# Will this change to a Trainium2 kernel pass its check?

The kernel runs 3 model parts in a row (aimv2, helium, llama1b) on the 8 cores of one Trainium2 chip. It is written with Tile and Bass and kept as a source tree under src/, which a build step joins into one file. The check builds it, runs it in the instruction-level simulator with the race detector on, and compares the outputs with a reference. The source before the change passes.

## The change

~~~diff
--- a/src/aimv2/loads.py
+++ b/src/aimv2/loads.py
@@ -1,31 +1,28 @@
-from src.aimv2.config import KT, TILES
+from src.aimv2.config import TILES
+from src.common import gains
 from src.common.types import P, ds
 def load_entry(k, p):
-    ins = k.ins
-    x = ins["aimv2_x"]
-    rows = [(f"x{t}", p.x[t], p.x[t][:], x[t * P : (t + 1) * P, :]) for t in range(TILES)]
-    gains = [
-        ("gains", k.gains.raw, k.gains.raw[0:8, :], ins["aimv2_g_a"][:].rearrange("(k p) -> k p", p=P)),
-        ("gains", k.gains.raw, k.gains.raw[8:16, :], ins["aimv2_g_m"][:].rearrange("(k p) -> k p", p=P)),
-        ("gains", k.gains.raw, k.gains.raw[16:32, :], ins["helium_g_a"][:].rearrange("(k p) -> k p", p=P)),
-        ("gains", k.gains.raw, k.gains.raw[32:48, :], ins["llama1b_g_a"][:].rearrange("(k p) -> k p", p=P)),
-    ]
+    ins, x = k.ins, k.ins["aimv2_x"]
+    rows = [(p.x[t], p.x[t][:], x[t * P : (t + 1) * P, :]) for t in range(TILES)]
+    first = gains.loads(k, k.gains.first, gains.FIRST)
     projections = []
     for part, w in enumerate((p.w1a, p.w1b)):
         for i, name in enumerate(("aimv2_w_q", "aimv2_w_k", "aimv2_w_v")):
             src = ins[name][part * 512 : part * 512 + 512, :].rearrange("(k p) c -> p k c", p=P)
-            projections.append(("w1", w, w[:, :, i, :], src))
-    k.stream.load("load_entry", rows[:1] + gains + rows[1:] + projections)
+            projections.append((w, w[:, :, i, :], src))
+    k.stream.load("load_entry", rows + first, ("sync", "scalar"))
+    k.stream.load("load_qkv", projections)
 def load_rest(k, p):
     ins = k.ins
     own = ins["aimv2_x"][:, ds(k.pid * P, P)].rearrange("(t p) c -> p t c", p=P)
     k.nc.sync.dma_start(p.xs[:], own)
     down = ins["aimv2_w_down"]
     k.stream.load("load_mlp", [
-        ("wo", p.wo, p.wo[:], ins["aimv2_w_o"][:, :].rearrange("(k p) c -> p k c", p=P)),
-        ("wg", p.wg, p.wg[:], ins["aimv2_w_gate"][:, :].rearrange("(k p) c -> p k c", p=P)),
-        ("wu", p.wu, p.wu[:], ins["aimv2_w_up"][:, :].rearrange("(k p) c -> p k c", p=P)),
-        ("wd", p.wd, p.wd[:, 0:2, :], down[0 : 2 * P, :].rearrange("(k p) c -> p k c", p=P)),
-        ("wd", p.wd, p.wd[0:96, 2, :], down[2 * P :, :]),
+        (p.wo, p.wo[:], ins["aimv2_w_o"][:, :].rearrange("(k p) c -> p k c", p=P)),
+        (p.wg, p.wg[:], ins["aimv2_w_gate"][:, :].rearrange("(k p) c -> p k c", p=P)),
+        (p.wu, p.wu[:], ins["aimv2_w_up"][:, :].rearrange("(k p) c -> p k c", p=P)),
+        (p.wd, p.wd[:, 0:2, :], down[0 : 2 * P, :].rearrange("(k p) c -> p k c", p=P)),
+        (p.wd, p.wd[0:96, 2, :], down[2 * P :, :]),
+        *gains.loads(k, k.gains.second, gains.SECOND),
     ])
 
--- a/src/aimv2/mlp_up.py
+++ b/src/aimv2/mlp_up.py
@@ -5,7 +5,7 @@
 GATE, UP, TURN = (4, 6), (5, 7), (0, 1)
 def gains(k, p, lane, w, tiles):
     for i in tiles:
-        g = k.consts.gains[:, GAIN_M + i : GAIN_M + i + 1]
+        g = k.consts.gains1[:, GAIN_M + i : GAIN_M + i + 1]
         if lane is k.act:
             n = lane.add(k.nc.scalar.activation(w[:, i, :], w[:, i, :], ACT.Copy, scale=g))
         else:
--- a/src/aimv2/qkv.py
+++ b/src/aimv2/qkv.py
@@ -6,7 +6,8 @@
     values = v[:].rearrange("p (t c) -> p t c", t=TILES)
     for i in range(KT):
         w = (p.w1a, p.w1b)[i // 4][:, i % 4, :, :]
-        gain = k.consts.gains[:, i : i + 1]
+        k.take(dve, "gains1")
+        gain = k.consts.gains1[:, i : i + 1]
         n = dve.add(nc.vector.tensor_scalar(w, w, gain, None, ALU.mult))
         pe.wait(n)
         one = dict(start=i == 0, stop=i == KT - 1)
--- a/src/common/consts.py
+++ b/src/common/consts.py
@@ -14,7 +14,8 @@
     "zeros": ([P, P], BF16),
     "identf": ([P, P], F32),
     "exponent": ([P, 4], F32),
-    "gains": ([P, 48], F32),
+    "gains1": ([P, 16], F32),
+    "gains2": ([P, 32], F32),
 }
 class Consts:
     def __init__(self, arena_, touched):
--- a/src/common/gains.py
+++ b/src/common/gains.py
@@ -1,14 +1,25 @@
 from src.common.arena import wide
 from src.common.types import BF16, P
-ROWS = 48
+FIRST = (("aimv2_g_a", 8), ("aimv2_g_m", 8))
+SECOND = (("helium_g_a", 16), ("llama1b_g_a", 16))
 class Gains:
     def __init__(self, arena_, at, end):
-        self.raw, self.end = arena_.place("gain_rows", [ROWS, P], BF16, at, end)
-def turn(k, number):
-    nc, raw, bank = k.nc, k.gains.raw, k.bank[number]
-    n = k.pe.add(nc.tensor.transpose(wide(bank)[:, 0:ROWS], raw[:], k.consts.ident[0:ROWS, 0:ROWS]))
+        self.first, at = arena_.place("gain_rows1", [16, P], BF16, at, end)
+        self.second, self.end = arena_.place("gain_rows2", [32, P], BF16, at, end)
+def loads(k, raw, inputs):
+    out, row = [], 0
+    for name, n in inputs:
+        out.append((raw, raw[row : row + n, :], k.ins[name][:].rearrange("(k p) -> k p", p=P)))
+        row += n
+    return out
+def turn(k, number, which):
+    nc, bank, columns = k.nc, k.bank[number], getattr(k.consts, f"gains{which}")
+    raw = (k.gains.first, k.gains.second)[which - 1]
+    rows = raw.shape[0]
+    k.take(k.pe, number)
+    n = k.pe.add(nc.tensor.transpose(wide(bank)[:, 0:rows], raw[:], k.consts.ident[0:rows, 0:rows]))
     k.pe.over(raw)
     k.dve.wait(n)
-    k.dve.add(nc.vector.tensor_copy(k.consts.gains[:], wide(bank)[:, 0:ROWS]))
+    k.give(k.dve.add(nc.vector.tensor_copy(columns[:], wide(bank)[:, 0:rows])), number, f"gains{which}")
     k.dve.over(bank)
 
--- a/src/common/stream.py
+++ b/src/common/stream.py
@@ -3,17 +3,14 @@
     def __init__(self, tc):
         self.tc, self.nc = tc, tc.nc
         self.ring = [tc.alloc_semaphore(f"load{i}") for i in range(RING)]
-        self.count = [0] * RING
-        self.next, self.at = 0, {}
-    def load(self, name, loads):
-        done = {}
+        self.next = 0
+    def load(self, name, loads, queues=("sync",)):
+        done, count = {}, {}
         with self.tc.tile_critical(name=name, done=done):
-            for key, tensor, dst, src in loads:
+            for j, (tensor, dst, src) in enumerate(loads):
                 i = self.next % RING
                 self.next += 1
-                self.count[i] += 16
-                self.nc.sync.dma_start(dst, src).then_inc(self.ring[i], 16)
-                seen = sum(16 for s, _ in done if s is self.ring[i])
-                done.setdefault((self.ring[i], seen + 16), []).append(tensor[:])
-                self.at.setdefault(key, []).append(i)
+                count[i] = count.get(i, 0) + 16
+                getattr(self.nc, queues[j % len(queues)]).dma_start(dst, src).then_inc(self.ring[i], 16)
+                done.setdefault((self.ring[i], count[i]), []).append(tensor[:])
 
--- a/src/helium/config.py
+++ b/src/helium/config.py
@@ -6,7 +6,7 @@
 COLUMNS = 512
 EPS = 1e-06
 SCALE = 0.088388348
-GAIN = 16
+GAIN = 0
 STAT = 1
 def z_tile(a, t):
     return a.zR[t], a.zR[t][:]
--- a/src/helium/loads.py
+++ b/src/helium/loads.py
@@ -6,9 +6,9 @@
     for w, first in ((b.wqkv, 0), (b.wtwin, 1024)):
         for c, n, name in ((0, HEADS * P, "helium_w_q"), (HEADS * P, P, "helium_w_k"), (HEADS * P + P, P, "helium_w_v")):
             src = ins[name][first : first + 1024, :].rearrange("(k p) c -> p k c", p=P)
-            loads.append(("wqkv", w, w[:, :, c : c + n], src))
+            loads.append((w, w[:, :, c : c + n], src))
     for raw, name in ((b.cosn, "helium_cos"), (b.sinn, "helium_sin")):
-        loads.append(("tables", raw, raw[:], ins[name][:, :].rearrange("(t p) c -> p t c", p=P)))
-    loads.append(("wo", b.wo, b.wo[:], ins["helium_w_o"][:, :].rearrange("(k p) c -> p k c", p=P)))
+        loads.append((raw, raw[:], ins[name][:, :].rearrange("(t p) c -> p t c", p=P)))
+    loads.append((b.wo, b.wo[:], ins["helium_w_o"][:, :].rearrange("(k p) c -> p k c", p=P)))
     k.stream.load("load_helium", loads)
 
--- a/src/helium/weights.py
+++ b/src/helium/weights.py
@@ -2,7 +2,8 @@
 from src.helium.config import GAIN
 def add_up(k, b, tiles):
     for i in tiles:
-        low, high = (k.consts.gains[:, GAIN + j : GAIN + j + 1] for j in (i, i + 8))
+        low, high = (k.consts.gains2[:, GAIN + j : GAIN + j + 1] for j in (i, i + 8))
+        k.take(k.act, "gains2")
         n = k.act.add(k.nc.scalar.activation(b.wtwin[:, i, :], b.wtwin[:, i, :], ACT.Copy, scale=high))
         k.dve.wait(n)
         b.at["added", i] = k.dve.add(k.nc.vector.scalar_tensor_tensor(
--- a/src/llama1b/config.py
+++ b/src/llama1b/config.py
@@ -8,6 +8,6 @@
 OUT = 256
 EPS = 1e-06
 SCALE = 0.125
-GAIN = 32
+GAIN = 16
 STAT = 2
 
--- a/src/llama1b/enter.py
+++ b/src/llama1b/enter.py
@@ -17,7 +17,7 @@
     k.exchange.gather(c.xR[:], c.xs[:], "R p j c -> S p R j c")
 def gain(k, c):
     x = c.xR[:].rearrange("p r j c -> p (r j) c")
-    columns = k.consts.gains[:, GAIN : GAIN + KT].unsqueeze(2).to_broadcast([P, KT, SEQS])
+    columns = k.consts.gains2[:, GAIN : GAIN + KT].unsqueeze(2).to_broadcast([P, KT, SEQS])
     c.at["gained"] = k.dve.add(k.nc.vector.tensor_tensor(c.xg[:], x, columns, ALU.mult))
     k.dve.over(c.xg)
     c.at["squared"] = k.dve.add(k.nc.vector.tensor_tensor(c.sq[:], x, x, ALU.mult))
--- a/src/llama1b/loads.py
+++ b/src/llama1b/loads.py
@@ -4,17 +4,17 @@
     def source(name):
         return k.ins[name][:, 0, :, :].rearrange("b (p t) e -> p b t e", p=P)
     k.stream.load("load_cache", [
-        ("kc", c.kc, c.kc[:], source("llama1b_k_past")),
-        ("vc", c.vc, c.vc[:], source("llama1b_v_past")),
+        (c.kc, c.kc[:], source("llama1b_k_past")),
+        (c.vc, c.vc[:], source("llama1b_v_past")),
     ])
 def load_weights(k, c):
     ins, loads = k.ins, []
     for first, n, name in ((0, HEADS * HEAD, "q"), (HEADS * HEAD, HEAD, "k"), ((HEADS + 1) * HEAD, HEAD, "v")):
         src = ins[f"llama1b_w_{name}"][:, :].rearrange("(k p) c -> p k c", p=P)
         for w, tiles in ((c.wqkv[0], slice(0, FIRST)), (c.wqkv[1], slice(FIRST, KT))):
-            loads.append(("wqkv", w, w[:, :, first : first + n], src[:, tiles, :]))
+            loads.append((w, w[:, :, first : first + n], src[:, tiles, :]))
     for raw, name in ((c.cosn, "cos"), (c.sinn, "sin")):
-        loads.append(("tables", raw, raw[:], ins[f"llama1b_{name}"][0:1, :].to_broadcast([SEQS, 32])))
-    loads.append(("wo", c.wo, c.wo[:], ins["llama1b_w_o"][:, :].rearrange("(k p) c -> p k c", p=P)))
+        loads.append((raw, raw[:], ins[f"llama1b_{name}"][0:1, :].to_broadcast([SEQS, 32])))
+    loads.append((c.wo, c.wo[:], ins["llama1b_w_o"][:, :].rearrange("(k p) c -> p k c", p=P)))
     k.stream.load("load_llama1b", loads)
 
--- a/src/schedule.py
+++ b/src/schedule.py
@@ -43,8 +43,8 @@
     return [
         (consts.first,),
         (a_loads.load_entry, a),
-        (gains.turn, 7),
         (a_norm.run, a),
+        (gains.turn, 7, 1),
         (a_loads.load_rest, a),
         (consts.rest,),
         (a_qkv.run, a),
@@ -67,6 +67,7 @@
         (o, a, t3), (o_send, a, t3), (o, a, t0), (o_send, a, t0),
         (a_up.squares, a, t2), (sums, a, t2), (roots, a, t2),
         (u, a, t2, 0), (turn, a, t1), (u, a, t2, 1), (act, a, t2), (down, a, t1), (a_down.send, a, t1),
+        (gains.turn, 1, 2),
         (h_weights.add_up, b, range(4)),
         (a_up.squares, a, t3), (sums, a, t3), (roots, a, t3),
         (u, a, t3, 0), (turn, a, t2), (u, a, t3, 1), (act, a, t3), (down, a, t2), (a_down.send, a, t2),
~~~

## Review

The diff splits the gain tile into gains1 and gains2 and adds calls to k.take in gains.turn, qkv and weights, and to k.give in gains.turn. Starting from those names: where are take, give, over and the gains tiles defined, and which lines of src use them?

~~~text
$ grep -rnE 'def (take|give|over|wait|add|place|turn|touched)\b|\.take\(|\.give\(|gains' src
src/aimv2/project.py:7:    k.take(k.pe, t)
src/aimv2/project.py:15:    k.give(k.act.add(nc.scalar.copy(p.x1f[t][:], out)), t)
src/aimv2/fold.py:8:    k.take(k.pe, BANK)
src/aimv2/fold.py:13:    k.give(n, BANK)
src/aimv2/fold.py:20:    k.take(k.pe, BANK)
src/aimv2/fold.py:25:    k.give(k.act.add(nc.scalar.copy(p.yn[t][:], out)), BANK)
src/aimv2/attention.py:9:    k.take(k.pe, t)
src/aimv2/attention.py:16:    k.give(n, t)
src/aimv2/attention.py:24:    k.take(k.pe, number)
src/aimv2/attention.py:31:    k.give(n, number)
src/aimv2/attention.py:36:    k.take(k.pe, number)
src/aimv2/attention.py:41:    k.give(k.act.add(nc.scalar.copy(p.mixs[t][:], bank[:, 0:P])), number)
src/aimv2/mlp_down.py:10:        k.take(k.pe, BANKS[g])
src/aimv2/mlp_down.py:18:        k.give(n, BANKS[g])
src/aimv2/mlp_up.py:6:def gains(k, p, lane, w, tiles):
src/aimv2/mlp_up.py:8:        g = k.consts.gains[:, GAIN_M + i : GAIN_M + i + 1]
src/aimv2/mlp_up.py:23:        k.take(k.pe, GATE[i], UP[i])
src/aimv2/mlp_up.py:34:    k.take(k.pe, number)
src/aimv2/mlp_up.py:43:    n = k.give(k.dve.add(norms.add_eps(nc.vector, p.mean[t][:], bank[:, 0:1], 4 * EPS)), number)
src/aimv2/mlp_up.py:54:    k.take(k.act, ("tanh", i))
src/aimv2/mlp_up.py:58:    k.take(k.dve, ("gate", i), ("hid", i))
src/aimv2/mlp_up.py:61:    k.give(n, GATE[i], ("tanh", i))
src/aimv2/mlp_up.py:65:    p.at["hidden", t] = k.give(n, UP[i], ("gate", i))
src/aimv2/mlp_up.py:67:def turn(k, p, t):
src/aimv2/mlp_up.py:71:    k.take(k.pe, TURN[i])
src/aimv2/mlp_up.py:74:    k.give(n, ("hid", i))
src/aimv2/mlp_up.py:78:    p.at["turned", t] = k.give(k.act.add(nc.scalar.copy(p.hidT[t][0:96, 2, :], out[0:96, 2, :])), TURN[i])
src/aimv2/loads.py:7:    gains = [
src/aimv2/loads.py:8:        ("gains", k.gains.raw, k.gains.raw[0:8, :], ins["aimv2_g_a"][:].rearrange("(k p) -> k p", p=P)),
src/aimv2/loads.py:9:        ("gains", k.gains.raw, k.gains.raw[8:16, :], ins["aimv2_g_m"][:].rearrange("(k p) -> k p", p=P)),
src/aimv2/loads.py:10:        ("gains", k.gains.raw, k.gains.raw[16:32, :], ins["helium_g_a"][:].rearrange("(k p) -> k p", p=P)),
src/aimv2/loads.py:11:        ("gains", k.gains.raw, k.gains.raw[32:48, :], ins["llama1b_g_a"][:].rearrange("(k p) -> k p", p=P)),
src/aimv2/loads.py:18:    k.stream.load("load_entry", rows[:1] + gains + rows[1:] + projections)
src/aimv2/qkv.py:9:        gain = k.consts.gains[:, i : i + 1]
src/schedule.py:11:from src.common import arena, consts, exchange, gains
src/schedule.py:36:        k.gains = gains.Gains(k.arena, k.consts.end, arena.CONSTS_END)
src/schedule.py:46:        (gains.turn, 7),
src/schedule.py:61:        (a_up.gains, a, k.dve, a.wg, range(8)), (a_up.gains, a, k.dve, a.wu, range(4)), (a_up.gains, a, k.act, a.wu, range(4, 8)),
src/common/arena.py:25:    def place(self, name, shape, dtype, at, end=SLAB):
src/common/gains.py:7:def turn(k, number):
(99 lines in all)
~~~

The listing showed the users of take and give in src/aimv2 but was cut at 40 of 99 lines, so the definitions of both stay unseen; gains.Gains is called at src/schedule.py:36, and the old turn, defined at src/common/gains.py:7, is a step at line 46. In what order do src/schedule.py's steps put consts.first, the loads, the turn and a_norm?

~~~text
$ cat -n src/schedule.py | sed -n '1,80p'
1	from contextlib import ExitStack
2	from src.aimv2 import attention as a_att
3	from src.aimv2 import fold as a_fold
4	from src.aimv2 import loads as a_loads
5	from src.aimv2 import mlp_down as a_down
6	from src.aimv2 import mlp_up as a_up
7	from src.aimv2 import norm as a_norm
8	from src.aimv2 import plan as a_plan
9	from src.aimv2 import project as a_project
10	from src.aimv2 import qkv as a_qkv
11	from src.common import arena, consts, exchange, gains
12	from src.common.core import Core
13	from src.common.play import play
14	from src.helium import attention as h_att
15	from src.helium import loads as h_loads
16	from src.helium import norm as h_norm
17	from src.helium import plan as h_plan
18	from src.helium import project as h_project
19	from src.helium import qkv as h_qkv
20	from src.helium import weights as h_weights
21	from src.llama1b import cache as l_cache
22	from src.llama1b import enter as l_enter
23	from src.llama1b import loads as l_loads
24	from src.llama1b import mix as l_mix
25	from src.llama1b import plan as l_plan
26	from src.llama1b import project as l_project
27	from src.llama1b import qkv as l_qkv
28	from src.llama1b import scores as l_scores
29	def run(tc, ins, outs):
30	    with ExitStack() as stack:
31	        k = Core(tc, ins, outs, stack)
32	        k.pid = k.nc.sync.partition_id()
33	        a = a_plan.Plan(k.arena)
34	        b = h_plan.Plan(k.arena, a.receive_end)
35	        c = l_plan.Plan(k.arena, b.work_end, b.receive_end)
36	        k.gains = gains.Gains(k.arena, k.consts.end, arena.CONSTS_END)
37	        k.own_slot = (k.nc.vector.partition_id() % 4) * 2
38	        with exchange.opened(tc, a.received + b.received + c.received, 32) as k.exchange, tc.manual_schedule():
39	            play(k, "enter", enter(k, a))
40	            play(k, "aimv2", aimv2(k, a, b, c))
41	            play(k, "helium", helium(k, a, b, c))
42	def enter(k, a):
43	    return [
44	        (consts.first,),
45	        (a_loads.load_entry, a),
46	        (gains.turn, 7),
47	        (a_norm.run, a),
48	        (a_loads.load_rest, a),
49	        (consts.rest,),
50	        (a_qkv.run, a),
51	    ]
52	def aimv2(k, a, b, c):
53	    t1, t2, t3, t0 = 1, 2, 3, 0
54	    s, w, m, m_send = a_att.scores, a_att.weights, a_att.mix, a_att.send
55	    o, o_send = a_project.run, a_project.send
56	    steps = [
57	        (s, a, t1), (s, a, t2), (w, a, t1), (s, a, t3), (w, a, t2), (m, a, t1), (m_send, a, t1),
58	        (s, a, t0), (w, a, t3), (m, a, t2), (m_send, a, t2), (w, a, t0),
59	        (o, a, t1), (o_send, a, t1), (m, a, t3), (m_send, a, t3), (o, a, t2), (o_send, a, t2), (m, a, t0), (m_send, a, t0),
60	        (h_loads.load_all, b),
61	        (a_up.gains, a, k.dve, a.wg, range(8)), (a_up.gains, a, k.dve, a.wu, range(4)), (a_up.gains, a, k.act, a.wu, range(4, 8)),
62	        (a_up.squares, a, t1),
63	    ]
64	    u, sums, roots, act, turn, down = a_up.products, a_up.sums, a_up.roots, a_up.activate, a_up.turn, a_down.run
65	    steps += [
66	        (u, a, t1, 0), (u, a, t1, 1), (sums, a, t1), (roots, a, t1), (act, a, t1),
67	        (o, a, t3), (o_send, a, t3), (o, a, t0), (o_send, a, t0),
68	        (a_up.squares, a, t2), (sums, a, t2), (roots, a, t2),
69	        (u, a, t2, 0), (turn, a, t1), (u, a, t2, 1), (act, a, t2), (down, a, t1), (a_down.send, a, t1),
70	        (h_weights.add_up, b, range(4)),
71	        (a_up.squares, a, t3), (sums, a, t3), (roots, a, t3),
72	        (u, a, t3, 0), (turn, a, t2), (u, a, t3, 1), (act, a, t3), (down, a, t2), (a_down.send, a, t2),
73	        (h_weights.add_up, b, range(4, 8)), (h_weights.angles, b),
74	        (a_fold.run, a, t1), (a_fold.send, a, t1), (a_fold.rows, a, t1), (a_fold.send_rows, a, t1),
75	        (l_loads.load_cache, c), (l_loads.load_weights, c),
76	        (a_up.squares, a, t0), (sums, a, t0), (roots, a, t0),
77	        (turn, a, t3), (down, a, t3), (a_down.send, a, t3),
78	        (a_fold.run, a, t2), (a_fold.send, a, t2), (a_fold.rows, a, t2), (a_fold.send_rows, a, t2),
79	    ]
80	    return steps
~~~

The first listing gave arena.place at src/common/arena.py:25 and the schedule line Gains(k.arena, k.consts.end, arena.CONSTS_END). Continuing from those names: where is CONSTS_END set, and where do take, give, over, wait and stream live outside src/aimv2?

~~~text
$ grep -rnE 'CONSTS_END|def (take|give|over|wait|add|play|load|touched|wide)\b|Lane\(|\.end\b|RING|Stream\(|tile_critical|stream\.at|stream\.count' src
src/schedule.py:36:        k.gains = gains.Gains(k.arena, k.consts.end, arena.CONSTS_END)
src/common/arena.py:15:CONSTS, CONSTS_END = 132 * K, 136 * K
src/common/arena.py:38:def wide(bank):
src/common/gains.py:6:        self.raw, self.end = arena_.place("gain_rows", [ROWS, P], BF16, at, end)
src/common/core.py:12:        self.stream = Stream(tc)
src/common/core.py:15:    def take(self, lane, *names):
src/common/core.py:17:    def give(self, mark, *names):
src/common/stream.py:1:RING = 24
src/common/stream.py:5:        self.ring = [tc.alloc_semaphore(f"load{i}") for i in range(RING)]
src/common/stream.py:6:        self.count = [0] * RING
src/common/stream.py:8:    def load(self, name, loads):
src/common/stream.py:10:        with self.tc.tile_critical(name=name, done=done):
src/common/stream.py:12:                i = self.next % RING
src/common/lanes.py:14:    def add(self, inst):
src/common/lanes.py:18:    def wait(self, *marks):
src/common/lanes.py:22:    def over(self, *tensors):
src/common/lanes.py:29:        self.pe = Lane(tc, nc.tensor, "pe")
src/common/lanes.py:30:        self.act = Lane(tc, nc.scalar, "act")
src/common/lanes.py:31:        self.dve = Lane(tc, nc.vector, "dve")
src/common/lanes.py:32:        self.pool = Lane(tc, nc.gpsimd, "pool")
src/common/lanes.py:41:        with self.tc.tile_critical(name=name, done=done):
src/common/consts.py:21:        self.tensors, self.end = arena_.lay(PLACES, arena.CONSTS, arena.CONSTS_END)
src/common/play.py:2:def play(k, name, steps):
src/build.py:158:def load(name):
~~~

The schedule puts gains.turn(7) at line 46 before a_norm.run; the grep for CONSTS_END gave take and give in src/common/core.py:15-17, lanes.py:14-41, play.py:2, and CONSTS 132*K to 136*K in arena.py:15. Continuing there: what does the body of core.py hold?

~~~text
$ grep -rnE '^.*(marks|free|over|done|tensors|bank|self\.).*$' src/common/core.py
8:        self.nc, self.ins, self.outs = tc.nc, ins, outs
9:        self.arena = Arena(tc.nc, stack)
10:        self.bank = self.arena.bank
11:        self.consts = Consts(self.arena, self.touched)
12:        self.stream = Stream(tc)
13:        self.exchange = None
14:        self.held = {}
16:        lane.wait(*(self.held.get(name) for name in names))
19:            self.held[name] = mark
~~~

Lane.add, wait and over stand at src/common/lanes.py:14-22 by the grep for CONSTS_END. What do those methods do, does wait skip marks, what does over record, and how does Lanes close the critical section at line 41 that play opens?

~~~text
$ cat -n src/common/lanes.py | sed -n '1,60p'
1	from contextlib import contextmanager
2	from dataclasses import dataclass
3	@dataclass(frozen=True)
4	class Mark:
5	    lane: "Lane"
6	    section: int
7	    n: int
8	class Lane:
9	    def __init__(self, tc, engine, name):
10	        self.engine, self.sem = engine, tc.alloc_semaphore(name)
11	        self.n, self.section, self.done = 0, 0, None
12	    def begin(self, section, done):
13	        self.n, self.section, self.done = 0, section, done
14	    def add(self, inst):
15	        inst.then_inc(self.sem, 1)
16	        self.n += 1
17	        return Mark(self, self.section, self.n)
18	    def wait(self, *marks):
19	        for m in marks:
20	            if m is not None and m.section == self.section:
21	                self.engine.wait_ge(m.lane.sem, m.n)
22	    def over(self, *tensors):
23	        self.done.setdefault((self.sem, self.n), []).extend(t[:] for t in tensors)
24	class Lanes:
25	    def __init__(self, tc):
26	        nc = tc.nc
27	        self.tc, self.sections = tc, 0
28	        self.touched = {}
29	        self.pe = Lane(tc, nc.tensor, "pe")
30	        self.act = Lane(tc, nc.scalar, "act")
31	        self.dve = Lane(tc, nc.vector, "dve")
32	        self.pool = Lane(tc, nc.gpsimd, "pool")
33	        self.all = (self.pe, self.act, self.dve, self.pool)
34	    @contextmanager
35	    def section(self, name):
36	        self.sections += 1
37	        self.touched.clear()
38	        done = {}
39	        for lane in self.all:
40	            lane.begin(self.sections, done)
41	        with self.tc.tile_critical(name=name, done=done):
42	            yield
43	            for lane in self.all:
44	                if lane.n:
45	                    lane.over(*self.touched.values())
~~~

The schedule hands its steps to play, defined at src/common/play.py:2 in the grep for CONSTS_END, and the diff adds a second gains.turn step. What does play do with steps such as loads that open their own critical section, and when does it flush?

~~~text
$ cat -n src/common/play.py | sed -n '1,40p'
1	OUTSIDE = ("send", "store", "load")
2	def play(k, name, steps):
3	    inside, count = [], 0
4	    def flush():
5	        nonlocal count
6	        if inside:
7	            with k.section(f"{name}{count}"):
8	                for fn, *args in inside:
9	                    fn(k, *args)
10	            inside.clear()
11	            count += 1
12	    for step in steps:
13	        if step[0].__name__.split("__")[-1].startswith(OUTSIDE):
14	            flush()
15	            step[0](k, *step[1:])
16	        else:
17	            inside.append(step)
18	    flush()
~~~

play.py:12-18 flushes at steps whose names start with send, store or load; lanes.py:18-21 skips marks of other sections, so takes across sections add no wait. Hazards open: constants space, banks 7 and 1, ring reuse, the scalar queue. Which lines of src/aimv2 name or index a bank, and does src/aimv2/norm.py touch bank 7?

~~~text
$ grep -rnE 'bank|BANKS?\b|TURN|\.over\(|number' src/aimv2
src/aimv2/norm.py:11:        lane.add(copy(p.hT[:, :, t * P : (t + 1) * P], wide(k.bank[t])[:].rearrange("p (k c) -> p k c", k=KT)))
src/aimv2/norm.py:12:        lane.over(k.bank[t], p.hT)
src/aimv2/norm.py:18:        pool.over(p.ssq[t])
src/aimv2/norm.py:21:        dve.over(p.x[t], p.r[t])
src/aimv2/norm.py:23:        out = wide(k.bank[t])[:].rearrange("p (k c) -> p k c", k=KT)
src/aimv2/norm.py:25:        pe.over(p.h[t])
src/aimv2/project.py:5:    nc, bank = k.nc, k.bank[t]
src/aimv2/project.py:6:    out = bank[:, 0:P]
src/aimv2/project.py:10:    k.pe.over(p.wo, p.mixR[t], p.xs)
src/aimv2/project.py:13:    k.dve.over(p.x1s[t])
src/aimv2/project.py:16:    k.act.over(bank, p.x1f[t])
src/aimv2/fold.py:4:BANK = 2
src/aimv2/fold.py:6:    nc, bank = k.nc, k.bank[BANK]
src/aimv2/fold.py:7:    out = bank[:, 0:P]
src/aimv2/fold.py:8:    k.take(k.pe, BANK)
src/aimv2/fold.py:10:    k.pe.over(p.dnR[t])
src/aimv2/fold.py:13:    k.give(n, BANK)
src/aimv2/fold.py:14:    k.dve.over(bank, p.x1f[t], p.ys[t])
src/aimv2/fold.py:18:    nc, bank = k.nc, k.bank[BANK]
src/aimv2/fold.py:19:    out = wide(bank)[:, 0:P]
src/aimv2/fold.py:20:    k.take(k.pe, BANK)
src/aimv2/fold.py:23:    k.pe.over(p.ys[t])
src/aimv2/fold.py:25:    k.give(k.act.add(nc.scalar.copy(p.yn[t][:], out)), BANK)
src/aimv2/fold.py:26:    k.act.over(bank, p.yn[t])
src/aimv2/attention.py:5:TURN = (4, 7)
src/aimv2/attention.py:8:    nc, bank = k.nc, k.bank[t]
src/aimv2/attention.py:10:    n = k.pe.add(nc.tensor.matmul(bank[:], p.qT[:, t * P : (t + 1) * P], p.kT[:], start=True, stop=True))
src/aimv2/attention.py:11:    k.pe.over(p.qT, p.kT)
src/aimv2/attention.py:13:    n = k.dve.add(softmax.negated_max(nc, p.nmax[t][:], bank[:]))
src/aimv2/attention.py:15:    p.at["powered", t] = n = k.act.add(softmax.exponents(nc, p.P[t][:], bank[:], p.nmax[t][:], p.rsum[t][:]))
src/aimv2/attention.py:17:    k.act.over(bank, p.nmax[t], p.P[t], p.rsum[t])
src/aimv2/attention.py:19:    nc, number = k.nc, TURN[turn_of(t) % 2]
src/aimv2/attention.py:20:    bank = k.bank[number]
src/aimv2/attention.py:23:    k.dve.over(p.rsum[t], p.rinv[t])
src/aimv2/attention.py:24:    k.take(k.pe, number)
src/aimv2/attention.py:26:    out = wide(bank)[:, 0:512].rearrange("p (j c) -> p j c", j=TILES)
src/aimv2/attention.py:28:    k.pe.over(p.P[t])
src/aimv2/attention.py:31:    k.give(n, number)
src/aimv2/attention.py:32:    k.dve.over(bank, p.PT[t])
src/aimv2/attention.py:34:    nc, number = k.nc, MIX[turn_of(t) % 2]
(85 lines in all)
~~~

src/aimv2/norm.py:11-23 indexes banks by t, and the printed lines show no bank 7 there, though the list was cut at 40 of 85. The diff adds a second gain_rows tile to the space after consts.end. Which sizes do the PLACES of src/common/consts.py have, and how do place and lay in src/common/arena.py advance and limit the offset?

~~~text
$ grep -rnE '": \(\[|arena_\.|touched|\bat\b|itemsize|assert|raise|CONSTS|K = |def (place|lay|wide)|return|alloc' src/common
src/common/arena.py:4:K = 1024
src/common/arena.py:15:CONSTS, CONSTS_END = 132 * K, 136 * K
src/common/arena.py:17:assert RECEIVE_END <= SLAB
src/common/arena.py:25:    def place(self, name, shape, dtype, at, end=SLAB):
src/common/arena.py:29:        assert at % 64 == 0 and at + size <= end, (name, at, size, end)
src/common/arena.py:30:        tensor = self.nc.alloc_sbuf_tensor_at(name, list(shape), dtype, offset=self.base + at)
src/common/arena.py:31:        self.used[name] = (at, at + size)
src/common/arena.py:32:        return tensor, -(-(at + size) // 64) * 64
src/common/arena.py:33:    def lay(self, places, at, end, prefix=""):
src/common/arena.py:36:            out[name], at = self.place(prefix + name, shape, dtype, at, end)
src/common/arena.py:37:        return out, at
src/common/arena.py:38:def wide(bank):
src/common/arena.py:39:    return bank.bitcast(BF16)
src/common/gains.py:5:    def __init__(self, arena_, at, end):
src/common/gains.py:6:        self.raw, self.end = arena_.place("gain_rows", [ROWS, P], BF16, at, end)
src/common/core.py:11:        self.consts = Consts(self.arena, self.touched)
src/common/core.py:20:        return mark
src/common/stream.py:5:        self.ring = [tc.alloc_semaphore(f"load{i}") for i in range(RING)]
src/common/stream.py:7:        self.next, self.at = 0, {}
src/common/stream.py:18:                self.at.setdefault(key, []).append(i)
src/common/lanes.py:10:        self.engine, self.sem = engine, tc.alloc_semaphore(name)
src/common/lanes.py:17:        return Mark(self, self.section, self.n)
src/common/lanes.py:28:        self.touched = {}
src/common/lanes.py:37:        self.touched.clear()
src/common/lanes.py:45:                    lane.over(*self.touched.values())
src/common/consts.py:6:    "ident": ([P, P], BF16),
src/common/consts.py:7:    "ones": ([P, P], BF16),
src/common/consts.py:8:    "causal": ([P, P], BF16),
src/common/consts.py:9:    "swap": ([P, P], BF16),
src/common/consts.py:10:    "pick": ([P, 16], BF16),
src/common/consts.py:11:    "own_key": ([64, 16], BF16),
src/common/consts.py:12:    "upper": ([64, P], BF16),
src/common/consts.py:13:    "stat": ([P, 4], BF16),
src/common/consts.py:14:    "zeros": ([P, P], BF16),
src/common/consts.py:15:    "identf": ([P, P], F32),
src/common/consts.py:16:    "exponent": ([P, 4], F32),
src/common/consts.py:17:    "gains": ([P, 48], F32),
src/common/consts.py:20:    def __init__(self, arena_, touched):
src/common/consts.py:21:        self.tensors, self.end = arena_.lay(PLACES, arena.CONSTS, arena.CONSTS_END)
src/common/consts.py:22:        self.touched = touched
(61 lines in all)
~~~

The sizes answer it: consts take 2304 bytes up to exponent, then 64 plus 128 for gains1 and gains2, then twice 256 for the rows, so 3008 of 4096. Open are bank 1 before the new second turn and after it. Which engines read bank 1 in src/aimv2/mlp_up.py, where TURN is (0, 1), and do take, give and over cover each reader?

~~~text
$ cat -n src/aimv2/mlp_up.py | sed -n '1,80p'
1	from src.aimv2.config import EPS, GAIN_M, HID, HIDDEN, KT, STAT, turn_of
2	from src.common import matmul, norms
3	from src.common.arena import wide
4	from src.common.types import ACT, ALU, P
5	GATE, UP, TURN = (4, 6), (5, 7), (0, 1)
6	def gains(k, p, lane, w, tiles):
7	    for i in tiles:
8	        g = k.consts.gains[:, GAIN_M + i : GAIN_M + i + 1]
9	        if lane is k.act:
10	            n = lane.add(k.nc.scalar.activation(w[:, i, :], w[:, i, :], ACT.Copy, scale=g))
11	        else:
12	            n = lane.add(lane.engine.tensor_scalar(w[:, i, :], w[:, i, :], g, None, ALU.mult))
13	        p.at["gained", id(w), i] = n
14	    lane.over(w)
15	def squares(k, p, t):
16	    x = p.x1R[t]
17	    p.at["squared", t] = k.dve.add(k.nc.vector.tensor_tensor(p.sq[t][:], x[:], x[:], ALU.mult))
18	    k.dve.over(x, p.sq[t])
19	def products(k, p, t, part):
20	    nc, i = k.nc, turn_of(t) % 2
21	    gate, up = k.bank[GATE[i]], k.bank[UP[i]]
22	    if part == 0:
23	        k.take(k.pe, GATE[i], UP[i])
24	    for j in range(part * KT // 2, (part + 1) * KT // 2):
25	        one = dict(start=j == 0, stop=j == KT - 1)
26	        k.pe.wait(p.at.get(("gained", id(p.wg), j)), p.at.get(("gained", id(p.wu), j)))
27	        nc.tensor.matmul(gate[:, 0:HIDDEN], p.x1R[t][:, j, :], p.wg[:, j, :], **one)
28	        inst = nc.tensor.matmul(up[:, 0:HIDDEN], p.x1R[t][:, j, :], p.wu[:, j, :], **one)
29	    p.at["multiplied", t] = k.pe.add(inst)
30	    k.pe.over(p.x1R[t], p.wg, p.wu, gate, up)
31	def sums(k, p, t):
32	    number = TURN[turn_of(t) % 2]
33	    bank = k.bank[number]
34	    k.take(k.pe, number)
35	    k.pe.wait(p.at["squared", t])
36	    column = k.consts.stat[:, STAT : STAT + 1]
37	    p.at["summed", t] = k.pe.add(matmul.accumulate(k.nc, bank[:, 0:1], [(p.sq[t][:, j, :], column) for j in range(KT)]))
38	    k.pe.over(p.sq[t], bank)
39	def roots(k, p, t):
40	    nc, number = k.nc, TURN[turn_of(t) % 2]
41	    bank = k.bank[number]
42	    k.dve.wait(p.at["summed", t])
43	    n = k.give(k.dve.add(norms.add_eps(nc.vector, p.mean[t][:], bank[:, 0:1], 4 * EPS)), number)
44	    k.dve.over(bank)
45	    k.pool.wait(n)
46	    n = p.at["rooted", t] = k.pool.add(norms.inverse_root(k, p.rh[t][:], p.mean[t][:]))
47	    k.pool.over(p.mean[t])
48	    k.dve.wait(n)
49	    p.at["halved", t] = k.dve.add(norms.twice_square(nc, p.c[t][:], p.rh[t][:]))
50	    k.dve.over(p.rh[t], p.c[t])
51	def activate(k, p, t):
52	    nc, i = k.nc, turn_of(t) % 2
53	    gate, up = k.bank[GATE[i]], k.bank[UP[i]]
54	    k.take(k.act, ("tanh", i))
55	    k.act.wait(p.at["multiplied", t], p.at["rooted", t])
56	    n = k.act.add(nc.scalar.activation(p.tanh[i][:], gate[:, 0:HIDDEN], ACT.Tanh, scale=p.rh[t][:]))
57	    k.act.over(p.rh[t])
58	    k.take(k.dve, ("gate", i), ("hid", i))
59	    k.dve.wait(n)
60	    n = k.dve.add(nc.vector.scalar_tensor_tensor(p.gate[i][:], p.tanh[i][:], 1.0, gate[:, 0:HIDDEN], ALU.add, ALU.mult))
61	    k.give(n, GATE[i], ("tanh", i))
62	    k.dve.over(gate, p.tanh[i])
63	    k.dve.wait(n, p.at["halved", t])
64	    n = k.dve.add(nc.vector.scalar_tensor_tensor(p.hid[i][:], up[:, 0:HIDDEN], p.c[t][:], p.gate[i][:], ALU.mult, ALU.mult))
65	    p.at["hidden", t] = k.give(n, UP[i], ("gate", i))
66	    k.dve.over(up, p.gate[i], p.c[t], p.hid[i])
67	def turn(k, p, t):
68	    nc, i = k.nc, turn_of(t) % 2
69	    bank = k.bank[TURN[i]]
70	    out = wide(bank)[:, 0 : 3 * P].rearrange("p (j c) -> p j c", j=3)
71	    k.take(k.pe, TURN[i])
72	    k.pe.wait(p.at["hidden", t])
73	    n = k.pe.add(matmul.turn_blocks(nc, out, p.hid[i], k.consts.ident, HID))
74	    k.give(n, ("hid", i))
75	    k.pe.over(p.hid[i])
76	    k.act.wait(n)
77	    k.act.add(nc.scalar.copy(p.hidT[t][:, 0:2, :], out[:, 0:2, :]))
78	    p.at["turned", t] = k.give(k.act.add(nc.scalar.copy(p.hidT[t][0:96, 2, :], out[0:96, 2, :])), TURN[i])
79	    k.act.over(bank, p.hidT[t])
~~~

The lines show bank 1: sums takes it and writes it on pe, roots reads it on dve and gives it, turn takes it on pe and gives it after act's copy, and each lists it with over; turn(t2) would take it from the new turn. Open: ring reuse, the scalar queue, leftover four-field loads or gains uses. Which lines of src use consts.gains, GAIN, stream calls or the sync queue?

~~~text
$ grep -rnE 'consts\.gains|\bGAIN\b|stream\.load|sync\.|scalar\.dma|gpsimd\.dma|BANKS =|MIX =|dma_start|loads\.append|k\.bank\[[0-9]\]|def turn_of' src
src/aimv2/config.py:10:def turn_of(t):
src/aimv2/fold.py:31:    k.nc.sync.dma_start(dst, p.yN[t][:])
src/aimv2/attention.py:6:MIX = (5, 6)
src/aimv2/mlp_down.py:4:BANKS = (2, 3)
src/aimv2/mlp_up.py:8:        g = k.consts.gains[:, GAIN_M + i : GAIN_M + i + 1]
src/aimv2/loads.py:18:    k.stream.load("load_entry", rows[:1] + gains + rows[1:] + projections)
src/aimv2/loads.py:22:    k.nc.sync.dma_start(p.xs[:], own)
src/aimv2/loads.py:24:    k.stream.load("load_mlp", [
src/aimv2/qkv.py:5:    q, kk, v = k.bank[4], k.bank[5], k.bank[6]
src/aimv2/qkv.py:9:        gain = k.consts.gains[:, i : i + 1]
src/schedule.py:32:        k.pid = k.nc.sync.partition_id()
src/common/arena.py:3:BANKS = 8
src/common/gains.py:12:    k.dve.add(nc.vector.tensor_copy(k.consts.gains[:], wide(bank)[:, 0:ROWS]))
src/common/stream.py:15:                self.nc.sync.dma_start(dst, src).then_inc(self.ring[i], 16)
src/llama1b/mix.py:4:BANK, MIX = 3, 2
src/llama1b/config.py:11:GAIN = 32
src/llama1b/project.py:16:    k.nc.sync.dma_start(k.outs[2][:, :], c.yN[:])
src/llama1b/enter.py:3:from src.llama1b.config import EPS, GAIN, KT, SEQS, STAT
src/llama1b/enter.py:20:    columns = k.consts.gains[:, GAIN : GAIN + KT].unsqueeze(2).to_broadcast([P, KT, SEQS])
src/llama1b/cache.py:4:BANKS = (6, 7)
src/llama1b/loads.py:6:    k.stream.load("load_cache", [
src/llama1b/loads.py:15:            loads.append(("wqkv", w, w[:, :, first : first + n], src[:, tiles, :]))
src/llama1b/loads.py:17:        loads.append(("tables", raw, raw[:], ins[f"llama1b_{name}"][0:1, :].to_broadcast([SEQS, 32])))
src/llama1b/loads.py:18:    loads.append(("wo", c.wo, c.wo[:], ins["llama1b_w_o"][:, :].rearrange("(k p) c -> p k c", p=P)))
src/llama1b/loads.py:19:    k.stream.load("load_llama1b", loads)
src/helium/config.py:9:GAIN = 16
src/helium/project.py:23:    k.nc.sync.dma_start(k.outs[1][t * P : (t + 1) * P, :], b.yN[t][:])
src/helium/weights.py:2:from src.helium.config import GAIN
src/helium/weights.py:5:        low, high = (k.consts.gains[:, GAIN + j : GAIN + j + 1] for j in (i, i + 8))
src/helium/loads.py:9:            loads.append(("wqkv", w, w[:, :, c : c + n], src))
src/helium/loads.py:11:        loads.append(("tables", raw, raw[:], ins[name][:, :].rearrange("(t p) c -> p t c", p=P)))
src/helium/loads.py:12:    loads.append(("wo", b.wo, b.wo[:], ins["helium_w_o"][:, :].rearrange("(k p) c -> p k c", p=P)))
src/helium/loads.py:13:    k.stream.load("load_helium", loads)
~~~

The complete lists answer it: each consts.gains use and each stream.load caller is in the diff. Every load in src was on sync; load_entry now alternates sync and scalar. What do the docs say on tile_critical with done, and on a semaphore reused between critical blocks?

~~~text
$ grep -rnE 'tile_critical|done=|alloc_semaphore|manual_schedule' docs
(library or docs, not printed)
~~~

The search pointed to docs/trainium-docs/programming-models/02-tile.md lines 118 to 176, where values in done count from the section's entry. Banks, ring reuse and the two-queue load depend on details. Does Tile wait at entry or per access, and what must hold for shared semaphores?

~~~text
$ cat -n docs/trainium-docs/programming-models/02-tile.md | sed -n '116,182p'
(library or docs, not printed)
~~~

Lines 147 to 160 say that values count from entry, and with done= Tile orders a body's instructions behind earlier uses of their tensors and holds an increment of a listed semaphore until the previous section's count on it is complete. That closes bank 1 and ring reuse across sections; build.py's renaming and the shape attribute of raw stay unread. Does the check confirm that the changed kernel runs clean?

## Verdict

1. The change splits the gains into two row tiles and two column tiles, turns the second set later in bank 1, moves turn 7 behind a_norm.run, and lets load_entry alternate sync and scalar.
2. Space: consts use 2304 + 64 + 128 = 2496 bytes, the rows 256 + 256, so 3008 of 4096 (arena.py:15, 29-32). Closed.
3. Before, gains crossed sections through Tile. play.py:12-18 flushes at load_rest, so the take in qkv is skipped by lanes.py:20; Tile orders it through the touched list (lanes.py:43-45). Closed.
4. In the second turn's section the act reader takes gains2; the dve reader follows through act's mark. The later add_up is in another section, which Tile orders. Closed.
5. Bank 1 weighs most: in an earlier section sums and roots of t2 list it with over (mlp_up.py:38, 44), so Tile makes the new transpose wait; turn(t2) takes the bank from the new dve mark (line 71). BANKS are 2 and 3. Closed.
6. Rings: load_entry uses 0-5, load_qkv 6-11, load_mlp 12-18, no ring twice in one section. A reused ring waits for its previous count, by Tile's page. Closed.
7. Columns: 8 + 8 and 16 + 16 rows fit GAIN 0 and 16; the grep of src shows no consts.gains use or load caller outside the diff. GAIN_M's value was not printed; likely 8.
8. Open, weighed low: build.py's renaming and raw.shape were not read; both likely work.

Forecast: passes.

## The check

~~~text
tile_stack_aimv2_helium_llama1b.py: 42 modules, 1380 lines
Relative error of output 0 in the simulator: 4.038e-03
Relative error of output 1 in the simulator: 6.257e-03
Relative error of output 2 in the simulator: 7.531e-03
1 passed
~~~

## What the pass rests on

The check passed: all three outputs match and the race detector was silent, so the risks left open came out clean. By the diff, add_up's take of gains2 would be what orders act behind the new column write inside one section. What else in add_up could make the first act reader wait, in the changed weights.py?

~~~text
$ cat -n src/helium/weights.py | sed -n '1,30p'
1	from src.common.types import ACT, ALU
2	from src.helium.config import GAIN
3	def add_up(k, b, tiles):
4	    for i in tiles:
5	        low, high = (k.consts.gains2[:, GAIN + j : GAIN + j + 1] for j in (i, i + 8))
6	        k.take(k.act, "gains2")
7	        n = k.act.add(k.nc.scalar.activation(b.wtwin[:, i, :], b.wtwin[:, i, :], ACT.Copy, scale=high))
8	        k.dve.wait(n)
9	        b.at["added", i] = k.dve.add(k.nc.vector.scalar_tensor_tensor(
10	            b.wqkv[:, i, :], b.wqkv[:, i, :], low, b.wtwin[:, i, :], ALU.mult, ALU.add))
11	    k.dve.over(b.wqkv, b.wtwin)
12	def angles(k, b):
13	    g = k.nc.gpsimd
14	    for wide, raw in ((b.cosf, b.cosn), (b.sinf, b.sinn)):
15	        for s in range(2):
16	            k.pool.add(g.tensor_copy(wide[:, :, :, s], raw[:]))
17	    k.pool.over(b.cosn, b.sinn, b.cosf, b.sinf)
~~~

Lines 3 to 11 of weights.py answer it: besides the take at line 6, nothing in add_up orders act behind the dve copy of gains2; the dve wait at line 8 points the other way. Does removing line 6 alone make the check fail, and does it report a race or an unwritten read?

In src/helium/weights.py the take of gains2 on act guards the activation that scales wtwin against the dve copy that gains.turn makes earlier in the same section. Tile adds no waits between instructions of one section's body, and gains2 has no earlier writer outside it. Without the take, act can read the column while pe still transposes the rows or dve still copies, so the read is unordered with the write: the race detector should report it, or the read should find unwritten bytes.

~~~diff
--- a/src/helium/weights.py
+++ b/src/helium/weights.py
@@ -3,7 +3,6 @@
 def add_up(k, b, tiles):
     for i in tiles:
         low, high = (k.consts.gains2[:, GAIN + j : GAIN + j + 1] for j in (i, i + 8))
-        k.take(k.act, "gains2")
         n = k.act.add(k.nc.scalar.activation(b.wtwin[:, i, :], b.wtwin[:, i, :], ACT.Copy, scale=high))
         k.dve.wait(n)
         b.at["added", i] = k.dve.add(k.nc.vector.scalar_tensor_tensor(
~~~

The build should succeed and the run should stop with a RaceCondition between the act activation reading gains2 at weights.py and the dve copy in gains.py, or with an uninitialized read of gains2 at the same activation.

~~~text
tile_stack_aimv2_helium_llama1b.py: 42 modules, 1379 lines
E   concourse.bass_interp.WorkerFailure: Worker process crashed during simulation: 1 (exit code 1), 2 (exit code 1), 3 (exit code 1), 4 (exit code 1), 5 (exit code 1), 6 (exit code 1), 7 (exit code 1), 8 (exit code 1)
E   Worker 1 raised RuntimeError: Attempt to read data for sbuf tensor timed_kernel/gains2_106 (id: 19) accessed memory that's uninitialized [len(self.mem_ids) = 237]
E   caused by RuntimeError: in instruction I-995: OpDebugInfo(OpDebugInfoData { op_name: None, tensorizer_id: None, filename: Some("tile_stack_aimv2_helium_llama1b.py"), lineno: Some(929), bass_funcname: Some("helium_weights__add_up"), kernel_name: Some("test_tile_stack_aimv2_helium_llama1b:timed_kernel"), 
E   (The other workers' errors are in this exception's `raised`, and on stderr.)
1 failed
~~~

## Why

In src/schedule.py, gains.turn(1, 2) and the first add_up follow a_down.send with no flush between them, so play puts both in one section. There dve copies bank 1 into gains2, act scales wtwin by its columns, and the take in src/helium/weights.py makes act wait for the copy's mark. By 02-tile.md, Tile inserts no wait between two instructions of a tile_critical body. With the take the check passed; with it alone removed, worker 1 stopped in helium_weights__add_up on an uninitialized read of gains2. The runs do not isolate bank 1, the load rings or the scalar queue. To carry away: add_up's gain read in the section that writes the column held with a wait on dve's mark and failed without it, while gain reads in later sections held without an effective take, before the change too.

Read before the verdict: src/schedule.py:1-80, src/common/lanes.py:1-60, src/common/play.py:1-40, src/aimv2/mlp_up.py:1-80, docs/trainium-docs/programming-models/02-tile.md:116-182.
